# Will this change to a Trainium2 kernel pass its check?

The kernel runs 3 model parts in a row (pe, gru, lumina) on the 8 cores of one Trainium2 chip. It is written with Tile and Bass and kept as a source tree under src/, which a build step joins into one file. The check builds it, runs it in the instruction-level simulator with the race detector on, and compares the outputs with a reference. The source before the change passes.

## The change

~~~diff
--- a/src/common/arena.py
+++ b/src/common/arena.py
@@ -12,8 +12,6 @@
         self.used = used
     def __getitem__(self, name):
         self.used.add(name)
-        return super().__getitem__(name)
-    def read(self, name):
         return super().__getitem__(name)
 class Arena:
     def __init__(self, nc):
--- a/src/gru/load.py
+++ b/src/gru/load.py
@@ -26,5 +26,5 @@
         k["gb_ol"].append(stream.load(sp, t["gb_ol"][32 * g : 32 * g + 32, :], ins["gru_b_o"][at : at + c.OUT_W].partition_broadcast(32)))
     return k
 def last_rows(nc, t, stream):
-    return [stream.load(nc.sync, t["gxl"][32 * g : 32 * g + 32, :], t.read("y_g")[64:96, c.OUT_W * (g % 2) : c.OUT_W * (g % 2) + c.OUT_W]) for g in range(4)]
+    return [stream.load(nc.sync, t["gxl"][32 * g : 32 * g + 32, :], t["y_g"][64:96, c.OUT_W * (g % 2) : c.OUT_W * (g % 2) + c.OUT_W]) for g in range(4)]
 
--- a/src/gru/out.py
+++ b/src/gru/out.py
@@ -25,7 +25,8 @@
     v = nc.vector
     for ticket in tk["gb_o"] + tk["gb_ol"] + tk["gxl"]:
         stream.need(v, ticket)
-    s.rs.up(v.tensor_tensor(out=t["gyp"][:, :], in0=t.read("y_g")[0:64, 0:768], in1=t["gb_o"][:, :], op=ALU.add))
+    s.y0.wait(v, 1)
+    s.rs.up(v.tensor_tensor(out=t["gyp"][:, :], in0=t["y_g"][0:64, 0:768], in1=t["gb_o"][:, :], op=ALU.add))
     s.rs.up(v.tensor_tensor(out=t["gxl"][:, :], in0=t["gxl"][:, :], in1=t["gb_ol"][:, :], op=ALU.add))
 def add_early(nc, a, t, s):
     s.rs.wait(nc.vector, 1)
--- a/src/gru/section.py
+++ b/src/gru/section.py
@@ -8,19 +8,21 @@
 FREES = (5, 11, 17, 19)
 def section(tc, a, t, k, ins, stream, tk, every):
     nc = tc.nc
-    s = Sems(tc, "g", own="ho fin", pe="pb pt pr pz pn pe pl dn fm ht bt", act="r z n hl da kp", dve="dv h t1 t2 zh om on hm yp yl fy y st fi fo hr rs",
+    s = Sems(tc, "g", own="ho fin", pe="pb pt pr pz pn pe pl dn fm ht bt yr", act="r z n hl da kp y0", dve="y1 dv h t1 t2 zh om on hm yp yl fy y st fi fo hr rs",
              pool="rv rp")
     done = {}
     a.used.clear()
     with tc.tile_critical(name="gru", done=done):
-        tk["gxl"] = load.last_rows(nc, t, stream)
         e = iter(range(mlp.M))
         for b in range(3):
             drive.all_rows(nc, a, t, s, stream, tk, b)
         drive.first_state(nc, a, t, k, s, stream, tk)
         for b in range(3, 6):
             drive.all_rows(nc, a, t, s, stream, tk, b)
-        down_e(nc, a, t, s, e, 5)
+        s.da.wait(nc.tensor, 2)
+        s.dv.wait(nc.tensor, 3)
+        mlp.turn_back(nc, a, t, k, s)
+        down_e(nc, a, t, s, e, 3)
         for gate in (0, 2, 1):
             drive.share(nc, a, t, s, stream, tk, 0, gate)
         for step in range(c.STEPS):
@@ -39,18 +41,10 @@
             recur.turn_state(nc, a, t, k, s, step, "on")
             down_e(nc, a, t, s, e, 2 if step + 1 < c.STEPS else 0)
         out.last(nc, a, t, s)
-        tk |= {"lw_o": [], "lw_gu": []}
-        for part in range(3):
-            s.dn.wait(nc.sync, part + 1)
-            tk["lw_o"] += l_load.w_o(nc, t, ins, stream, part)
-            if part < 2:
-                s.hm.wait(nc.sync, 2 * part + 3)
-                tk["lw_gu"].append(l_load.gate_up(nc, t, ins, stream, part))
-        s.dn.wait(nc.sync, 4)
-        tk |= l_load.rows(nc, t, every, stream)
         recur.store_rest(nc, a, t, s, 0)
         for b in (1, 3, 5):
             drive.store_all(nc, a, t, s, b)
+        mlp.store_rows(nc, a, t, s, 0)
         for step in range(c.STEPS):
             if step:
                 recur.keep(nc, t, s, step)
@@ -62,6 +56,19 @@
         recur.store_main(nc, a, t, s, 0)
         for b in (0, 2, 4):
             drive.store_all(nc, a, t, s, b)
+        mlp.store_rows(nc, a, t, s, 1)
+        s.y0.wait(nc.sync, 1)
+        s.y1.wait(nc.sync, 1)
+        tk["gxl"] = load.last_rows(nc, t, stream)
+        tk |= {"lw_o": [], "lw_gu": []}
+        for part in range(3):
+            s.dn.wait(nc.sync, part + 1)
+            tk["lw_o"] += l_load.w_o(nc, t, ins, stream, part)
+            if part < 2:
+                s.hm.wait(nc.sync, 2 * part + 3)
+                tk["lw_gu"].append(l_load.gate_up(nc, t, ins, stream, part))
+        s.dn.wait(nc.sync, 4)
+        tk |= l_load.rows(nc, t, every, stream)
         for step in range(c.STEPS):
             recur.products(nc, a, t, s, step)
             recur.store_main(nc, a, t, s, step + 1)
--- a/src/pe/front.py
+++ b/src/pe/front.py
@@ -7,19 +7,19 @@
 def names(op, *numbers):
     return " ".join(f"{op}{n}" for n in numbers)
 LAST = attention.PER * len(attention.BLOCKS)
-PE = """H14 T0 H8 T1 H5 c0 H3 T2 B K0 c1 T3 Q0 c2 T4 x0 V0 c3 T5 c4 T6 K1 c5 T7 T8 y0 K2 T9 x1 V1 k0 q0
+PE = """H6 A H8 T0 H8 T1 H5 c0 H3 T2 B K0 c1 T3 Q0 c2 T4 x0 V0 c3 T5 c4 T6 K1 c5 T7 T8 y0 K2 T9 x1 V1 k0 q0
         K3 x2 V2a x3 V2b k1 k2 s0 Q1a V3a s1 s2 w0 Q1b k3 s3 w1 V3b y1 q1 s4 w2 V4 w3 s5 w4 s6 w5 Q2a s7 s8 w6 Q2b
         s9 w7 y2 s10 w8 q2 s11 w9
         """ + " ".join(f"s{n + 2} w{n}" for n in range(10, LAST - 2)) + f" w{LAST - 2} w{LAST - 1}"
 ACT = "T0 T1 c0 W T2 B K0 c1 T3 Q0 c2 T4 V0 c3 T5 c4 T6 K1 c5 T7 T8 K2 T9 V1 K3 V2 e0 e1 e2 Q1 e3 V3 e4 V4 e5 e6 e7 Q2 " + names("e", *range(8, LAST))
-DVE = """S0 G0 N0 S1 G1 S2 N1 G2 A W N2 S3 G3 S4 N3 G4 S5 x0 N4 G5 S6 X0 N5 G6 S7 N6 G7 S8 N7 G8 S9 N8 G9 y0 x1 N9
+DVE = """S0 G0 A N0 S1 G1 S2 N1 G2 W N2 S3 G3 S4 N3 G4 S5 x0 N4 G5 S6 X0 N5 G6 S7 N6 G7 S8 N7 G8 S9 N8 G9 y0 x1 N9
          Y0 X1 x2 k0 x3 X2 q0 X3 Z0 k1 k2 k3 y1 q1 Y1 Z1 d0 y2 Y2 Z2 q2 d1 d2 d3 d4"""
 POOL = "R0 R1 D0 R2 D1 R3 D2 R4 D3 R5 D4 R6 D5 R7 R8 R9"
 TURNS = Turns(pe=PE, act=ACT, dve=DVE)
 UNIT = {"K": 0, "Q": 1, "k": 0, "q": 1, "x": 0, "y": 1, "X": 0, "Y": 1}
 def section(tc, a, t, k, ins, stream):
     nc, tk = tc.nc, {}
-    s = Sems(tc, "pf", own="ws fg fin", pe="bm tr ct pj rt nr pv st2 po fl qt", act="be ht cs qb vv ex ln qs",
+    s = Sems(tc, "pf", own="ws fg fin", pe="gt bm tr ct pj rt nr pv st2 po fl qt", act="be ht cs qb vv ex ln qs",
              dve="vec st ag hr t1 qc ro sq nk kb bd cl fm rc nd", pool="ve rs cd bz")
     def pe(order):
         for op, i, part in steps(order):
@@ -30,6 +30,8 @@
                 ln_a.transpose(nc, a, t, k, s, i)
             elif op == "B":
                 ln_a.biases(nc, a, t, s, stream, tk)
+            elif op == "A":
+                ln_a.turn_vectors(nc, a, t, s, stream, tk)
             elif op == "H":
                 warm(nc, a, t, i, 7)
             elif op in "xy":
@@ -70,7 +72,7 @@
             elif op == "N":
                 ln_a.normalize(nc, t, s, i)
             elif op == "A":
-                ln_a.gain(nc, t, s, stream, tk)
+                ln_a.gain(nc, a, t, s)
             elif op == "W":
                 ln_a.scale_weights(nc, t, s, stream, tk, nc.vector, range(4, 8))
             elif op in "xy":
@@ -95,11 +97,11 @@
     with tc.tile_critical(name="pe_front", done=done):
         tk.update(l_load.cond(nc, t, ins, stream))
         tk.update(load.first(nc, t, ins, stream))
-        load.tables(nc, t, ins, stream, tk, nc.gpsimd, 0)
+        for j in range(2):
+            load.tables(nc, t, ins, stream, tk, nc.gpsimd, j)
         pe("H6 M")
         mod.silu(nc, a, t, s)
         nc.scalar.preload_act_table_set("natural_log_exp_and_others")
-        load.tables(nc, t, ins, stream, tk, nc.scalar, 1)
         tk.update(load.second(nc, t, s, ins, stream, tk))
         tk.update(l_load.modulation(nc, t, ins, stream))
         s.bz.up(nc.gpsimd.memset(t["bvrow"][:, :], 0.0))
--- a/src/pe/ln_a.py
+++ b/src/pe/ln_a.py
@@ -3,14 +3,22 @@
 from src.pe import config as c
 AF = mybir.ActivationFunctionType
 ALU = mybir.AluOpType
-def gain(nc, t, s, stream, tk):
-    stream.need(nc.vector, tk["gb"][0])
-    s.vec.up(nc.vector.tensor_copy(t["gain"][:, :], t["gb_a"][:, 0, :]))
+def turn_vectors(nc, a, t, s, stream, tk):
+    for j, ticket in enumerate(tk["gb"]):
+        stream.need(nc.tensor, ticket)
+        for ch in range(c.K):
+            last = nc.tensor.matmul(a.bank(5, 1, at=8 * j + ch), lhsT=t["gb_row"][:, j, ch :: c.K], rhs=t["ones"][0:1, 0:1], start=True, stop=True, skip_group_check=True)
+    s.gt.up(last)
+def gain(nc, a, t, s):
+    s.gt.wait(nc.vector, 1)
+    nc.vector.tensor_copy(t["gain"][:, :], a.bank(5, 8))
+    s.vec.up(nc.vector.tensor_copy(t["gb_a"][:, :], a.bank(5, 8, at=8)))
 def biases(nc, a, t, s, stream, tk):
     pe = nc.tensor
-    for ticket in [tk["gb"][1]] + tk["w"] + tk["b"]:
+    for ticket in tk["w"] + tk["b"]:
         stream.need(pe, ticket)
-    b_a, one = t["gb_a"][:, 1, :], t["ones"][0:1, 0:1]
+    s.vec.wait(pe, 1)
+    b_a, one = t["gb_a"], t["ones"][0:1, 0:1]
     for m in range(2):
         for ch in range(c.K):
             pe.matmul(a.bank(6, 1, at=m), lhsT=t["wraw"][:, m, ch, :], rhs=b_a[:, ch : ch + 1], start=ch == 0, stop=False)
--- a/src/pe/load.py
+++ b/src/pe/load.py
@@ -11,7 +11,7 @@
         k["x", i] = stream.load(sp, t["x"][:, i, :], x[:, i, :])
         for m, name in weights.get(i, ()):
             k["w"].append(stream.load(sp, t["wraw"][:, m, :, :], ins[name].rearrange("(p j) n -> p j n", j=8)))
-    k["gb"] = [stream.load(act, t["gb_a"][:, j, :], ins[name].rearrange("(p j) -> p j", j=8)) for j, name in enumerate(("pe_g_a", "pe_b_a"))]
+    k["gb"] = [stream.load(act, t["gb_row"][:, j, :], ins[name][:].partition_broadcast(1)) for j, name in enumerate(("pe_g_a", "pe_b_a"))]
     k["b"] = [stream.load(act, t["braw"][:, j, :], ins[name][:].partition_broadcast(1)) for j, name in enumerate(("pe_b_q", "pe_b_k", "pe_b_v"))]
     return k
 def own_rows(nc, t, ins):
--- a/src/pe/mlp.py
+++ b/src/pe/mlp.py
@@ -35,16 +35,20 @@
     s.dn.wait(nc.vector, i + 1)
     s.xm.wait(nc.vector, 2)
     s.yt.up(nc.vector.scalar_tensor_tensor(t["gxT"][:, ch, :], g_part(a, i), t["vec"][:, 48 + ch : 49 + ch], t["xT"][:, ch, :], ALU.mult, ALU.add))
-def turn_back(nc, a, t, k, s, which):
-    s.ge.wait(nc.tensor, M)
-    for i in which:
-        ch = CHUNKS[i]
-        s.yt.wait(nc.tensor, i + 1)
-        last = nc.tensor.transpose(a.bank_bf(4, 128, rows=slice(0, 96), at=128 * ch), t["gxT"][:, ch, :], k.ident)
-    s.yr.up(last)
-def store_rows(nc, a, t, s):
-    s.yr.wait(nc.scalar, s.yr.count())
-    s.y.up(nc.scalar.copy(t["y_g"][:, :], a.bank_bf(4, 1024, rows=slice(0, 96))))
+ROW_BANKS = (5, 7)
+def turn_back(nc, a, t, k, s):
+    for ch in range(8):
+        last = nc.tensor.transpose(a.bank_bf(ROW_BANKS[ch // 4], 128, rows=slice(0, 96), at=128 * (ch % 4)), t["gxT"][:, ch, :], k.ident)
+        if ch % 4 == 3:
+            s.yr.up(last)
+def store_rows(nc, a, t, s, half):
+    eng = nc.vector if half else nc.scalar
+    s.yr.wait(eng, half + 1)
+    out, ps = t["y_g"][:, 512 * half : 512 * half + 512], a.bank_bf(ROW_BANKS[half], 512, rows=slice(0, 96))
+    if half:
+        s.y1.up(eng.tensor_copy(out, ps))
+    else:
+        s.y0.up(eng.copy(out, ps))
 def down_e(nc, a, t, i):
     for n in range(2):
         last = nc.tensor.matmul(a.bank(6, rows=slice(64 * n, 64 * n + 64)), lhsT=t["hid"][:, i, 96:160], rhs=t["w_down"][:, i, 512 * n : 512 * n + 512], start=i == 0, stop=False, skip_group_check=True)
--- a/src/pe/mlp_section.py
+++ b/src/pe/mlp_section.py
@@ -6,7 +6,7 @@
 from src.pe import ln_m, mlp
 def section(tc, a, t, k, ins, stream, tk, every):
     nc = tc.nc
-    s = Sems(tc, "pm", own="ge yt y fin", pe="mt gt lt lp up dn yr", pool="ld", dve="mc lf lw lc se gm xm lq ls lb lf2")
+    s = Sems(tc, "pm", own="ge yt fin", pe="mt gt lt lp up dn", pool="ld", dve="mc lf lw lc se gm xm lq ls lb lf2")
     done = {}
     a.used.clear()
     with tc.tile_critical(name="pe_mlp", done=done):
@@ -31,10 +31,8 @@
         s.lc.wait(nc.tensor, 1)
         for i in range(8):
             mlp.down_g(nc, a, t, s, stream, tk, i)
-        mlp.turn_back(nc, a, t, k, s, range(8))
         for m in range(mlp.M):
             mlp.gelu(nc, a, t, s, m)
-        mlp.store_rows(nc, a, t, s)
         tables.duplicate(nc, t, s, stream, tk)
         s.gm.up(nc.vector.memset(t["gh0"][:, :], 0.0))
         ln_m.residual(nc, a, t, s)
@@ -47,5 +45,5 @@
         for i in range(8):
             fold.projections(nc, t, s, stream, tk, range(3 * i, 3 * i + 3) if i < 2 else range(i + 4, i + 5))
             mlp.finish_g(nc, a, t, s, i)
-        close(nc, a, s, done, "dve act pe pool", [(s.ge, ["hid"]), (s.yt, ["gxT", 0, 1]), (s.y, ["y_g", 2])], [every])
+        close(nc, a, s, done, "dve act pe pool", [(s.ge, ["hid", 2]), (s.yt, ["gxT", 0, 1])], [every])
 
--- a/src/pe/out.py
+++ b/src/pe/out.py
@@ -2,14 +2,11 @@
 from src.pe import config as c
 def buffers(nc):
     return nc.dram_tensor("y0_g", [c.ROWS - c.FIRST, c.D], BF), nc.dram_tensor("y0_e", [c.FIRST, c.D], BF)
-def sends_g(t, buf):
-    place = lambda rank: buf[:, :].rearrange("(t r i) f -> r t i f", t=6, r=8)[rank]
-    return [(place, t["y_g"][:, :])]
-def sends_e(t, buf):
-    place = lambda rank: buf[:, :].rearrange("(r m) (n f) -> r n m f", r=8, n=2)[rank]
-    return [(place, t["y_e"][:, :])]
-def store_g(nc, bufs, out, here):
-    return nc.sync.dma_start(out=out[c.FIRST :, :], in_=bufs[0][:, :], cond=here)
-def store_e(nc, bufs, out, here):
-    return nc.sync.dma_start(out=out[0 : c.FIRST, :], in_=bufs[1][:, :], cond=here)
+def sends(t, bufs):
+    g = lambda rank: bufs[0][:, :].rearrange("(t r i) f -> r t i f", t=6, r=8)[rank]
+    e = lambda rank: bufs[1][:, :].rearrange("(r m) (n f) -> r n m f", r=8, n=2)[rank]
+    return [(g, t["y_g"][:, :]), (e, t["y_e"][:, :])]
+def store(nc, bufs, out, here):
+    return (nc.sync.dma_start(out=out[c.FIRST :, :], in_=bufs[0][:, :], cond=here),
+            nc.sync.dma_start(out=out[0 : c.FIRST, :], in_=bufs[1][:, :], cond=here))
 
--- a/src/pe/plan.py
+++ b/src/pe/plan.py
@@ -16,7 +16,8 @@
     "vec": ("D", 3136, (128, 64), F32),
     "lbd": ("D", 3776, (128, 8), F32),
     "gain": ("D", 3328, (128, 8), F32),
-    "gb_a": ("D", 3424, (128, 2, 8), BF),
+    "gb_a": ("D", 3424, (128, 8), BF),
+    "gb_row": ("D", 34816, (1, 2, 1024), BF),
     "mv": ("D", 3456, (128, 16, 2), F32),
     "rs": ("D", 3584, (128, 16), F32),
     "beff": ("D", 3648, (128, 4), F32),
--- a/src/schedule.py
+++ b/src/schedule.py
@@ -44,23 +44,22 @@
     mlp_section.section(tc, a, t, k, ins, stream, tk, every)
     tc.no_sync_barrier()
     y0, y1 = pe_out.buffers(nc), gru_out.buffer(nc)
-    to_first(tc, pe_out.sends_g(t, y0[0]), [y0[0][:, :]], "y0")
-    tc.no_sync_barrier()
     def before_norm():
         tc.no_sync_barrier()
         gru_section.section(tc, a, t, k, ins, stream, tk, every)
     arrived = exchange.gather(tc, t["hn_all"][:, :, :, :], t["hn_own"][:, :, :], "R p q i -> S p R q i", hold=True, body=before_norm)
-    order.behind(tc, pe_out.store_g(nc, y0, outs[0], pid == 0), arrived, "as below")
     tc.no_sync_barrier()
-    to_first(tc, pe_out.sends_e(t, y0[1]) + gru_out.sends(t, y1), [y0[1][:, :], y1[:, :]], "y1")
+    to_first(tc, pe_out.sends(t, y0), [x[:, :] for x in y0], "y0")
     flag = l_true_max.load_flag(nc, t)
     def before_heads():
         sections.attend(tc, a, t, k, ins, stream, tk)
         l_true_max.again(tc, a, t, k, flag)
     exchange.scatter(tc, [(t["lrecv"][:, :, :, :], t["lsend"][:, :, :, :])], "R p S n i -> S p R n i", before_heads)
+    to_first(tc, gru_out.sends(t, y1), [y1[:, :]], "y1")
+    tc.no_sync_barrier()
     sections.project(tc, a, t, k, ins, stream, tk)
     arrived = exchange.gather(tc, t["lh2_all"][:, :, :, :], t["lh2_own"][:, :, :], "R p q i -> S p R q i")
-    for store in (pe_out.store_e(nc, y0, outs[0], pid == 0), nc.sync.dma_start(out=outs[1][:, :], in_=y1[:, :], cond=pid == 0)):
+    for store in (*pe_out.store(nc, y0, outs[0], pid == 0), nc.sync.dma_start(out=outs[1][:, :], in_=y1[:, :], cond=pid == 0)):
         order.behind(tc, store, arrived, "output stores run beside the layers' work, not beside the exchanges")
     sums = lambda u, body: exchange.scatter(tc, [(t[f"lpr{u}"][:, :], t[f"lps{u}"][:, :])], "R (S i) f -> S (R i) f", body)
     here = pid == 0, pid_act == 0
~~~

## Review

The diff places a new tile gb_row at offset 34816 of region D in src/pe/plan.py and shrinks gb_a. Its hunk prints only some of the other tiles. Which tiles of region D in this plan cover bytes 34816 to 38912, the 2 x 1024 x 2 bytes of gb_row, and where does y_g lie?

~~~text
$ cat -n src/pe/plan.py | sed -n '1,80p'
1	from src.common.arena import BF, F32, I32
2	PLAN = {
3	    "x": ("A", 0, (128, 10, 1024), BF),
4	    "hT": ("A", 20480, (128, 8, 1280), BF),
5	    "wraw": ("A", 40960, (128, 3, 8, 128), BF),
6	    "wqkv": ("A", 47104, (128, 3, 8, 128), BF),
7	    "hrow0": ("A", 53248, (128, 1024), BF),
8	    "hrow1": ("A", 55296, (128, 1024), BF),
9	    "hrow2": ("D", 30720, (128, 1024), BF),
10	    "qk0": ("A", 57344, (128, 2, 1280), BF),
11	    "csrow": ("A", 62464, (128, 2, 10, 32), BF),
12	    "w_down": ("A", 0, (128, 32, 1024), BF),
13	    "w_up0": ("B", 0, (128, 8, 2048), BF),
14	    "w_up1": ("B", 32768, (128, 8, 2048), BF),
15	    "w_o": ("C", 0, (128, 8, 1024), BF),
16	    "vec": ("D", 3136, (128, 64), F32),
17	    "lbd": ("D", 3776, (128, 8), F32),
18	    "gain": ("D", 3328, (128, 8), F32),
19	    "gb_a": ("D", 3424, (128, 2, 8), BF),
20	    "mv": ("D", 3456, (128, 16, 2), F32),
21	    "rs": ("D", 3584, (128, 16), F32),
22	    "beff": ("D", 3648, (128, 4), F32),
23	    "raw": ("D", 3680, (128, 2, 12), F32),
24	    "ksm": ("D", 3360, (128, 16), F32),
25	    "fm": ("D", 3808, (128, 8), F32),
26	    "flag": ("D", 3840, (1, 1), I32),
27	    "fmx": ("D", 2912, (128, 2, 3), F32),
28	    "cosT": ("D", 4096, (128, 1280), BF),
29	    "sinT": ("D", 6656, (128, 1280), BF),
30	    "Q": ("D", 9216, (128, 1280), BF),
31	    "K": ("D", 11776, (128, 1280), BF),
32	    "csdup": ("D", 19456, (128, 2, 10, 128), BF),
33	    "V": ("D", 14336, (128, 10, 192), BF),
34	    "bvrow": ("D", 18176, (128, 128), BF),
35	    "braw": ("D", 28672, (1, 3, 128), BF),
36	    "sq0": ("D", 25600, (128, 512), BF),
37	    "sq1": ("D", 26624, (128, 512), BF),
38	    "rope_tmp": ("D", 32768, (128, 2, 512), BF),
39	    "PT": ("D", 19456, (128, 3, 1024), BF),
40	    "nmx": ("D", 27648, (128, 10, 2), BF),
41	    "nmT": ("D", 28160, (128, 256), BF),
42	    "rc": ("D", 30720, (128, 2, 256), F32),
43	    "cl": ("D", 61440, (128, 2, 256), F32),
44	    "send": ("D", 34816, (128, 8, 160), BF),
45	    "recv": ("D", 37376, (128, 8, 160), BF),
46	    "xo_g": ("D", 39936, (96, 1024), BF),
47	    "xo_e": ("D", 41984, (128, 512), BF),
48	    "ls_a": ("D", 43008, (128, 1024), BF),
49	    "b_down": ("D", 46848, (1, 1024), BF),
50	    "b_o": ("D", 49152, (1, 1024), BF),
51	    "ls_m": ("D", 53248, (1, 1024), BF),
52	    "xb_g": ("D", 55296, (96, 1024), F32),
53	    "xb_e": ("D", 59392, (128, 512), F32),
54	    "h2T": ("D", 61440, (128, 8, 160), BF),
55	    "ones": ("D", 64000, (128, 128), BF),
56	    "vrow": ("D", 64256, (64, 128), BF),
57	    "hid": ("D", 4096, (128, 32, 160), BF),
58	    "lb_o": ("D", 19456, (1, 1024), BF),
59	    "xT": ("D", 19456, (128, 8, 96), F32),
60	    "tmp_e": ("D", 16640, (128, 512), F32),
61	    "h2_g": ("D", 25600, (96, 1024), BF),
62	    "h2_e": ("D", 27648, (128, 512), BF),
63	    "y_g": ("D", 28672, (96, 1024), BF),
64	    "y_e": ("D", 30720, (128, 512), BF),
65	}
~~~

The printed plan answers both points: gb_row shares bytes 34816 to 38912 with send (34816 to 37376) and recv (37376 to 39936), and y_g lies at 28672 of D. In src/schedule.py, whose hunk the diff shows, which sections and exchanges stand between the front's loads and the later uses, and in which order?

~~~text
$ cat -n src/schedule.py | sed -n '1,80p'
1	from src.common import exchange, order
2	from src.common.arena import Arena
3	from src.common.consts import Consts
4	from src.common.first import to_first
5	from src.common.sems import Sems
6	from src.common.stream import Stream
7	from src.gru import out as gru_out
8	from src.gru import section as gru_section
9	from src.gru.plan import PLAN as GRU_PLAN
10	from src.lumina import attention_true_max as l_true_max
11	from src.lumina import mod, sections
12	from src.lumina import out as l_out
13	from src.lumina.plan import EARLY as LUMINA_EARLY
14	from src.lumina.plan import PLAN as LUMINA_PLAN
15	from src.pe import attention_true_max, back, front, load, mlp_section
16	from src.pe import out as pe_out
17	from src.pe.plan import PLAN as PE_PLAN
18	def run(tc, ins, outs):
19	    nc = tc.nc
20	    Sems.start()
21	    a = Arena(nc)
22	    k = Consts(tc, a)
23	    t = a.place(PE_PLAN)
24	    a.place(LUMINA_EARLY)
25	    a.place(GRU_PLAN)
26	    a.place(LUMINA_PLAN)
27	    nc.vector.memset(t["ones"][:, :], 1.0)
28	    nc.vector.memset(t["V"][:, :, 64:128], 1.0)
29	    k.early(nc)
30	    k.sums(nc)
31	    tc.no_sync_barrier()
32	    stream = Stream(tc)
33	    def before_mix():
34	        tk = front.section(tc, a, t, k, ins, stream)
35	        tc.no_sync_barrier()
36	        load.own_rows(nc, t, ins)
37	        pid = nc.sync.partition_id()
38	        tc.no_sync_barrier()
39	        attention_true_max.again(tc, a, t, k)
40	        return tk, (pid, nc.scalar.partition_id())
41	    tk, (pid, pid_act) = exchange.scatter(tc, [(t["recv"][:, :, :], t["send"][:, :, :])], body=before_mix)
42	    back.section(tc, a, t, k, ins, stream, tk)
43	    every = mod.gather(tc, t)
44	    mlp_section.section(tc, a, t, k, ins, stream, tk, every)
45	    tc.no_sync_barrier()
46	    y0, y1 = pe_out.buffers(nc), gru_out.buffer(nc)
47	    to_first(tc, pe_out.sends_g(t, y0[0]), [y0[0][:, :]], "y0")
48	    tc.no_sync_barrier()
49	    def before_norm():
50	        tc.no_sync_barrier()
51	        gru_section.section(tc, a, t, k, ins, stream, tk, every)
52	    arrived = exchange.gather(tc, t["hn_all"][:, :, :, :], t["hn_own"][:, :, :], "R p q i -> S p R q i", hold=True, body=before_norm)
53	    order.behind(tc, pe_out.store_g(nc, y0, outs[0], pid == 0), arrived, "as below")
54	    tc.no_sync_barrier()
55	    to_first(tc, pe_out.sends_e(t, y0[1]) + gru_out.sends(t, y1), [y0[1][:, :], y1[:, :]], "y1")
56	    flag = l_true_max.load_flag(nc, t)
57	    def before_heads():
58	        sections.attend(tc, a, t, k, ins, stream, tk)
59	        l_true_max.again(tc, a, t, k, flag)
60	    exchange.scatter(tc, [(t["lrecv"][:, :, :, :], t["lsend"][:, :, :, :])], "R p S n i -> S p R n i", before_heads)
61	    sections.project(tc, a, t, k, ins, stream, tk)
62	    arrived = exchange.gather(tc, t["lh2_all"][:, :, :, :], t["lh2_own"][:, :, :], "R p q i -> S p R q i")
63	    for store in (pe_out.store_e(nc, y0, outs[0], pid == 0), nc.sync.dma_start(out=outs[1][:, :], in_=y1[:, :], cond=pid == 0)):
64	        order.behind(tc, store, arrived, "output stores run beside the layers' work, not beside the exchanges")
65	    sums = lambda u, body: exchange.scatter(tc, [(t[f"lpr{u}"][:, :], t[f"lps{u}"][:, :])], "R (S i) f -> S (R i) f", body)
66	    here = pid == 0, pid_act == 0
67	    sums(0, lambda: sections.first_tile(tc, a, t, k, stream, tk))
68	    sections.second_tile(tc, a, t, k, stream, tk)
69	    l_out.send(tc, t, 0, lambda: sections.finish(tc, a, t, k, 0))
70	    sums(1, lambda: sections.second_down(tc, a, t, k, stream, tk))
71	    l_out.send(tc, t, 1, lambda: sections.finish(tc, a, t, k, 1))
72	    for u in range(2):
73	        l_out.store(nc, t, outs[2], u, here)
~~~

The result shows exchange.scatter at line 41 with recv and send as its pair and before_mix as its body, in which front.section runs. As gb_row lies over both, what in src/common/exchange.py clears, reads or writes recv or send, and can a remote core write recv before the body ends?

~~~text
$ cat -n src/common/exchange.py | sed -n '1,70p'
1	ALL = [list(range(8))]
2	def nothing():
3	    return None
4	def scatter(tc, pairs, pattern="R p S f -> S p R f", body=nothing):
5	    with tc.collective(replica_groups=ALL, shared_outs=[r for r, _ in pairs], sems=len(pairs)) as cc:
6	        made = body()
7	        for (recv, send), sem in zip(pairs, cc.sems):
8	            n = cc.remote_dma_broadcast_einops(recv, send, remote_sem=sem, rearrange=pattern)
9	            cc.wait_inc(sem, n, acquire=[recv])
10	    return made
11	def gather(tc, recv, send, pattern="R p f -> S p R f", hold=False, body=nothing):
12	    with tc.collective(replica_groups=ALL, shared_outs=[recv], sems=1) as cc:
13	        body()
14	        n = cc.remote_dma_broadcast_einops(recv, send, remote_sem=cc.sems[0], repeat=pattern)
15	        return cc.wait_inc(cc.sems[0], n, acquire=[recv], block_collective=hold)
16	def publish(tc, sends, wholes, stream="outputs", body=nothing):
17	    with tc.collective(replica_groups=ALL, shared_outs=wholes, sems=1, stream=stream) as cc:
18	        body()
19	        n = 0
20	        for recv, send, pattern, sizes in sends:
21	            n += cc.remote_dma_broadcast_einops(recv, send, remote_sem=cc.sems[0], repeat=pattern, sizes=sizes)
22	        cc.wait_inc(cc.sems[0], n, acquire=wholes)
~~~

The result shows that the collective is entered with recv in shared_outs before the body runs, and the broadcast is issued after it; those lines do not show when peers may write. Where do the libraries and their semantics define collective and shared_outs, so that the point at which remote writes become allowed can be read?

~~~text
$ grep -rnE shared_outs lib/concourse
(library or docs, not printed)
~~~

The grep named shared_outs as a parameter of collective at line 2271 of lib/concourse/tile.py, and uses of it at 2429 and 2445. The same question decides gb_row over recv: at entry, is there a barrier or announcement to the peers, and which earlier local accesses does it wait for?

~~~text
$ cat -n lib/concourse/tile.py | sed -n '2325,2404p'
(library or docs, not printed)
~~~

Those lines describe the collective starting its barrier at construction, with, outside HBM pairs, the first step alone high priority and carrying the shared APs, and the body's first operation waiting on the last step. How do the lines from 2405 on build that first signal: on which engine, and does it depend on local accesses that come later, such as gb_row in the body?

~~~text
$ cat -n lib/concourse/tile.py | sed -n '2405,2484p'
(library or docs, not printed)
~~~

Those lines show the first signal as a gpsimd remote semaphore update in a high priority block at construction, ahead of the body. What does lib/concourse/tile.py from 2485 on attach to it for shared_outs, and do the lines refuse a local write to those bytes in the body or merely order accesses made earlier?

~~~text
$ cat -n lib/concourse/tile.py | sed -n '2485,2555p'
(library or docs, not printed)
~~~

The exchange lines leave it open how bytes are shared between gb_row, send and recv in Tile's eyes. The diff also edits src/common/arena.py, where __getitem__ records used names and read does not. How does Arena place tiles, and how are their accesses handed to Tile for ordering?

~~~text
$ cat -n src/common/arena.py | sed -n '1,75p'
1	from concourse import mybir
2	BF = mybir.dt.bfloat16
3	F32 = mybir.dt.float32
4	I32 = mybir.dt.int32
5	SIZE = {BF: 2, F32: 4, I32: 4}
6	REGIONS = {"A": (0, 65536), "B": (65536, 65536), "C": (131072, 16384), "D": (147456, 65344)}
7	TOTAL = 212800
8	BANK = 512
9	class Tensors(dict):
10	    def __init__(self, used):
11	        super().__init__()
12	        self.used = used
13	    def __getitem__(self, name):
14	        self.used.add(name)
15	        return super().__getitem__(name)
16	    def read(self, name):
17	        return super().__getitem__(name)
18	class Arena:
19	    def __init__(self, nc):
20	        self.nc = nc
21	        base = -(-nc.sbuf_base // 32) * 32
22	        self.slab = nc.alloc_sbuf_tensor("arena_slab", [128, TOTAL], mybir.dt.uint8)
23	        self.base = base
24	        self.pairs = [nc.alloc_psum_tensor(f"banks{2 * i}{2 * i + 1}", [128, 2 * BANK], F32) for i in range(4)]
25	        self.used = set()
26	        self.t = Tensors(self.used)
27	    def place(self, plan):
28	        for name, (region, offset, shape, dtype) in plan.items():
29	            start, room = REGIONS[region]
30	            size = SIZE[dtype]
31	            for n in shape[1:]:
32	                size *= n
33	            assert offset % 32 == 0 and offset + size <= room, (name, offset, size, room)
34	            assert name not in self.t, name
35	            self.t[name] = self.nc.alloc_sbuf_tensor_at(name, list(shape), dtype, offset=self.base + start + offset)
36	        return self.t
37	    def bank(self, i, cols=BANK, rows=slice(0, 128), at=0):
38	        start = BANK * (i % 2) + at
39	        assert start + cols <= 2 * BANK
40	        self.used.add(i // 2)
41	        return self.pairs[i // 2][rows, start : start + cols]
42	    def bank_bf(self, i, cols=2 * BANK, rows=slice(0, 128), at=0):
43	        return self.bank(i, cols // 2, rows, at // 2).bitcast(BF)
44	    def whole(self, *names):
45	        out = []
46	        for n in names:
47	            x = self.pairs[n] if isinstance(n, int) else dict.__getitem__(self.t, n)
48	            out.append(x[tuple(slice(None) for _ in x.shape)])
49	        return out
50	    def touched(self, *but):
51	        names = [n for n in self.used if n not in but]
52	        return self.whole(*sorted(names, key=str))
~~~

Outside HBM pairs, tile.py lines 2480 to 2491 release the shared APs with the entry signal and show no refusal for body accesses; arena.py places tiles at fixed offsets, and recording is by name. For gb_row over recv and y_g living into the gru section: which tiles over all of src start at offsets 20000 to 39999 of region D?

~~~text
$ grep -rnE '": \("D", [23][0-9]{4},' src
src/pe/plan.py:9:    "hrow2": ("D", 30720, (128, 1024), BF),
src/pe/plan.py:35:    "braw": ("D", 28672, (1, 3, 128), BF),
src/pe/plan.py:36:    "sq0": ("D", 25600, (128, 512), BF),
src/pe/plan.py:37:    "sq1": ("D", 26624, (128, 512), BF),
src/pe/plan.py:38:    "rope_tmp": ("D", 32768, (128, 2, 512), BF),
src/pe/plan.py:40:    "nmx": ("D", 27648, (128, 10, 2), BF),
src/pe/plan.py:41:    "nmT": ("D", 28160, (128, 256), BF),
src/pe/plan.py:42:    "rc": ("D", 30720, (128, 2, 256), F32),
src/pe/plan.py:44:    "send": ("D", 34816, (128, 8, 160), BF),
src/pe/plan.py:45:    "recv": ("D", 37376, (128, 8, 160), BF),
src/pe/plan.py:46:    "xo_g": ("D", 39936, (96, 1024), BF),
src/pe/plan.py:61:    "h2_g": ("D", 25600, (96, 1024), BF),
src/pe/plan.py:62:    "h2_e": ("D", 27648, (128, 512), BF),
src/pe/plan.py:63:    "y_g": ("D", 28672, (96, 1024), BF),
src/pe/plan.py:64:    "y_e": ("D", 30720, (128, 512), BF),
src/gru/plan.py:6:    "gtr": ("D", 27136, (128, 6, 64), BF),
src/gru/plan.py:7:    "gb_ol": ("D", 27904, (128, 384), BF),
src/gru/plan.py:8:    "gxT": ("D", 38656, (128, 8, 96), BF),
src/gru/plan.py:11:    "gdn": ("D", 25600, (97, 768), BF),
src/lumina/plan.py:27:    "lwqkv": ("D", 31744, (128, 6, 576), BF),
src/lumina/plan.py:43:    "hn_all": ("D", 22528, (128, 8, 6, 32), BF),
~~~

The list shows gb_row under send, recv, lwqkv (31744 to 38656) and the start of gxT (38656 to 40192), and no tile starting within y_g's 28672 to 30720 except braw. Still open: does the race detector compare peers' writes into recv with local accesses made between the entry's release and the acquire, and does the build refuse these? Which docs lines treat that?

~~~text
$ grep -rnE 'shared_outs|race detector|remote (write|dma).*(race|order)|same engine|own engine' docs
(library or docs, not printed)
~~~

The docs lines say, in the part on pool reuse, that a signal which lets peers write a tile has to name it, and elsewhere that unordered accesses of two engines to the same PSUM bank and quadrant are reported; they printed no refusal of a body access to recv. For turn_vectors on bank 5 and turn_back on banks 5 and 7: which lines use those banks in src/pe and src/gru?

~~~text
$ grep -rnE 'bank(_bf)?\((5|7|c\.|[A-Za-z_]+[^0-9,]*,?)|BANK[A-Z_]* = ' src
src/pe/proj.py:6:    return a.bank(n, rows=slice(0, 96)) if own == "g" else a.bank(2)
src/pe/mlp.py:6:UP_BANKS = (0, 1, 4, 5)
src/pe/mlp.py:15:    ps = a.bank(UP_BANKS[m % 4], 160)
src/pe/mlp.py:21:    s.ge.up(nc.scalar.activation(t["hid"][:, m, :], a.bank(UP_BANKS[m % 4], 160), AF.Gelu_apprx_tanh, bias=t["vec"][:, 16 + m : 17 + m]))
src/pe/mlp.py:57:            last = nc.tensor.matmul(a.bank(bank, rows=slice(64 * n, 64 * n + 64)), lhsT=t["ones"][0:1, 0:64], rhs=t[x][:, 512 * n : 512 * n + 512], start=bank == 1, stop=True, skip_group_check=True)
src/pe/attention_true_max.py:20:                ps = a.bank(h, w)
src/pe/attention_true_max.py:37:                nc.tensor.matmul(a.bank(pair + h, Q, at=Q * kt), lhsT=t["K"][head(h), 128 * j : 128 * j + 128], rhs=t["Q"][head(h), q], start=True, stop=False)
src/pe/attention_true_max.py:38:                nc.tensor.matmul(a.bank(pair + h, Q, at=Q * kt), lhsT=t["ones"][row, :], rhs=t["nmT"][row, :], start=False, stop=True)
src/pe/attention_true_max.py:40:        nc.scalar.activation(p, a.bank(pair, 1024), AF.Exp, scale=c.SCALE)
src/pe/attention_true_max.py:44:                nc.tensor.matmul(a.bank(bank, Q, at=Q * h), lhsT=t["V"][:, j, 64 * h : 64 * h + 128], rhs=p[:, 512 * h + Q * kt : 512 * h + Q * kt + Q],
src/pe/attention_true_max.py:48:        nc.vector.reciprocal(rc, a.bank(bank, Q, rows=head(1 - h), at=Q * h))
src/pe/attention_true_max.py:50:        attend.weigh(nc, out, cut(a.bank(bank, Q, rows=head(h), at=Q * h)), cut(rc))
src/pe/ln_a.py:55:    ps, h = a.bank_bf(i % 2), t[f"hrow{i % 3}"]
src/pe/ln_a.py:61:    ps = a.bank_bf(i % 2).rearrange("p (c r) -> p c r", c=c.K)
src/pe/attention.py:29:            last = nc.tensor.matmul(a.bank(pair_of(n) + h, Q, at=Q * kt), lhsT=t["K"][head(h), 128 * j : 128 * j + 128], rhs=t["Q"][head(h), q], start=True, stop=True, skip_group_check=True)
src/pe/attention.py:36:    s.ex.up(nc.scalar.activation(t["PT"][:, n % 3, :], a.bank(pair_of(n), 1024), AF.Exp, bias=t["ksm"][:, BIAS + u : BIAS + u + 1], scale=c.SCALE))
src/pe/attention.py:63:        s.cl.up(v.tensor_scalar(cl[head(h)], a.bank(bank, Q, rows=head(1 - h), at=Q * h), FLOOR, None, ALU.max))
src/pe/attention.py:79:        s.nd.up(attend.weigh(nc, out, cut(a.bank(bank, Q, rows=head(h), at=Q * h)), cut(rc[head(h)])))
src/pe/qkv.py:8:BANK = (2, 3, 2, 3, 7, 6, 2)
src/pe/qkv.py:9:TURN_BANK = (4, 5, 4, 7, 7, 6, 7)
src/pe/qkv.py:12:V_BANK = 6
src/pe/qkv.py:51:        last = nc.tensor.matmul(a.bank(BANK[m], n), lhsT=t["wqkv"][:, col, ch, :], rhs=t["hT"][:, ch, at : at + n], start=ch == 0, stop=ch == c.K - 1, skip_group_check=True)
src/pe/qkv.py:58:    s.qb.up(nc.scalar.activation(t["qk0"][:, col, at : at + n], a.bank(BANK[m], n), AF.Identity, bias=t["beff"][:, col : col + 1]))
src/pe/qkv.py:64:    s.rt.up(nc.tensor.matmul(a.bank(TURN_BANK[m], n), lhsT=k.rot, rhs=t["qk0"][:, col, at : at + n], start=True, stop=True, skip_group_check=True))
src/pe/qkv.py:72:    s.t1.up(nc.vector.tensor_tensor(out=tmp, in0=a.bank(TURN_BANK[m], n), in1=t["sinT"][:, cols], op=ALU.mult))
src/pe/qkv.py:88:    s.nr.up(nc.tensor.matmul(a.bank(BANK[m], n), lhsT=k.head_mean, rhs=t[f"sq{m % 2}"][:, 0:n], start=True, stop=True, skip_group_check=True))
src/pe/qkv.py:92:    s.nk.up(nc.vector.tensor_reduce(out=t["ksm"][:, at : at + 1], in_=a.bank(BANK[m], n), axis=AX.X, op=ALU.max))
src/pe/qkv.py:113:        ps = a.bank(V_BANK, 128, at=128 * i)
src/pe/qkv.py:122:    s.vv.up(nc.scalar.copy(out, a.bank(V_BANK, 256).rearrange("p (n x d) -> p n x d", n=2, x=2)))
src/gru/drive.py:3:BLOCK, BANKS = 384, (0, 1, 2, 5, 7, 3)
src/gru/drive.py:19:    out = a.bank(BANKS[b], BLOCK, rows=slice(0, 96))
src/gru/drive.py:26:    src, out = a.bank(BANKS[b], BLOCK, rows=slice(0, 96)), driven(t, BLOCK * b, BLOCK)[0:96]
src/gru/drive.py:41:        pe.matmul(a.bank(gate, c.W, rows(g)), lhsT=t["gsel"][:, step, :], rhs=driven(t, c.D * gate + c.W * g, c.W), start=True, stop=gate == 2, skip_group_check=True)
src/gru/recur.py:17:            out = a.bank(gate, c.W, rows(g), at=c.W if gate == 2 else 0)
src/gru/recur.py:24:    s.r.up(nc.scalar.activation(t["gr"][:, :], a.bank(R, c.W), AF.Sigmoid))
src/gru/recur.py:27:    s.z.up(nc.scalar.activation(t["gz"][:, :], a.bank(Z, c.W), AF.Sigmoid))
src/gru/recur.py:36:    s.t1.up(v.tensor_tensor(out=t["gt"][:, :], in0=a.bank(N, c.W, at=c.W), in1=t["gr"][:, :], op=ALU.mult))
src/gru/recur.py:38:    s.t2.up(v.tensor_tensor(out=t["gt"][:, :], in0=a.bank(N, c.W), in1=t["gt"][:, :], op=ALU.add))
src/gru/out.py:12:            last = nc.tensor.matmul(a.bank(bank, w, rows=slice(0, 64)), lhsT=t["gtr"][:, q, :], rhs=t["gw_o"][:, q, at : at + w], start=q == 0, stop=q == c.K - 1)
src/gru/out.py:34:        s.yp.up(nc.vector.tensor_tensor(out=t["gyp"][:, at : at + w], in0=a.bank(bank, w, rows=slice(0, 64)), in1=t["gyp"][:, at : at + w], op=ALU.add))
(64 lines in all)
~~~

The grep shows bank 5 as TURN_BANK in qkv.py, and drive blocks 3 and 4 on banks 5 and 7, which the diff's da and dv waits address; 64 lines matched, 40 printed. In src/gru/section.py, where do the vector engine's y_g add, the stores and the sync engine's gxl load stand, and can that order block?

~~~text
$ cat -n src/gru/section.py | sed -n '1,80p'
1	from src.common.sems import Sems, close
2	from src.common.warm import warm
3	from src.gru import config as c
4	from src.gru import drive, load, out, recur
5	from src.lumina import fold, ln
6	from src.lumina import load as l_load
7	from src.pe import mlp
8	FREES = (5, 11, 17, 19)
9	def section(tc, a, t, k, ins, stream, tk, every):
10	    nc = tc.nc
11	    s = Sems(tc, "g", own="ho fin", pe="pb pt pr pz pn pe pl dn fm ht bt", act="r z n hl da kp", dve="dv h t1 t2 zh om on hm yp yl fy y st fi fo hr rs",
12	             pool="rv rp")
13	    done = {}
14	    a.used.clear()
15	    with tc.tile_critical(name="gru", done=done):
16	        tk["gxl"] = load.last_rows(nc, t, stream)
17	        e = iter(range(mlp.M))
18	        for b in range(3):
19	            drive.all_rows(nc, a, t, s, stream, tk, b)
20	        drive.first_state(nc, a, t, k, s, stream, tk)
21	        for b in range(3, 6):
22	            drive.all_rows(nc, a, t, s, stream, tk, b)
23	        down_e(nc, a, t, s, e, 5)
24	        for gate in (0, 2, 1):
25	            drive.share(nc, a, t, s, stream, tk, 0, gate)
26	        for step in range(c.STEPS):
27	            for gate in (0, 2, 1):
28	                recur.state_share(nc, a, t, s, stream, tk, step, gate)
29	            if step + 1 < c.STEPS:
30	                drive.share(nc, a, t, s, stream, tk, step + 1, 0)
31	                down_e(nc, a, t, s, e, 1)
32	                drive.share(nc, a, t, s, stream, tk, step + 1, 2)
33	                warm(nc, a, t, 1)
34	            else:
35	                out.early(nc, a, t, s, stream, tk)
36	            recur.turn_state(nc, a, t, k, s, step, "zh")
37	            if step + 1 < c.STEPS:
38	                drive.share(nc, a, t, s, stream, tk, step + 1, 1)
39	            recur.turn_state(nc, a, t, k, s, step, "on")
40	            down_e(nc, a, t, s, e, 2 if step + 1 < c.STEPS else 0)
41	        out.last(nc, a, t, s)
42	        tk |= {"lw_o": [], "lw_gu": []}
43	        for part in range(3):
44	            s.dn.wait(nc.sync, part + 1)
45	            tk["lw_o"] += l_load.w_o(nc, t, ins, stream, part)
46	            if part < 2:
47	                s.hm.wait(nc.sync, 2 * part + 3)
48	                tk["lw_gu"].append(l_load.gate_up(nc, t, ins, stream, part))
49	        s.dn.wait(nc.sync, 4)
50	        tk |= l_load.rows(nc, t, every, stream)
51	        recur.store_rest(nc, a, t, s, 0)
52	        for b in (1, 3, 5):
53	            drive.store_all(nc, a, t, s, b)
54	        for step in range(c.STEPS):
55	            if step:
56	                recur.keep(nc, t, s, step)
57	            recur.gates(nc, a, t, s, step)
58	            recur.store_rest(nc, a, t, s, step + 1)
59	        for ticket in tk["gh0"]:
60	            stream.need(nc.vector, ticket)
61	        s.h.up(nc.vector.tensor_copy(t["gh"][:, :], t["gh0"][:, :]))
62	        recur.store_main(nc, a, t, s, 0)
63	        for b in (0, 2, 4):
64	            drive.store_all(nc, a, t, s, b)
65	        for step in range(c.STEPS):
66	            recur.products(nc, a, t, s, step)
67	            recur.store_main(nc, a, t, s, step + 1)
68	            if step == 3:
69	                out.residuals(nc, t, s, stream, tk)
70	        out.add_last(nc, a, t, s)
71	        s.yl.wait(nc.vector, 1)
72	        ln.stats(nc, t, s, t["gyl"][:, :])
73	        out.add_early(nc, a, t, s)
74	        down_e(nc, a, t, s, e, 5)
75	        ln.mix(nc, a, t, k, s, 2)
76	        ln.unmix(nc, a, t, s, 2)
77	        ln.rstd(nc, t, k, s)
78	        ln.normalize_first(nc, t, s)
79	        down_e(nc, a, t, s, e, 5)
80	        ln.transpose(nc, a, t, k, s, t["lh1"], 2, 3)
~~~

The printed section is the source before the change, with the gxl load at line 16 and out.residuals at line 69; the diff puts the two y_g stores ahead of out.residuals and the gxl load behind waits for y0 and y1, so no cycle shows in these lines; the add's sources and later down_e counts were not all read. The weightiest finding is gb_row over recv. Does the check report an unordered remote write there?

## Verdict

1. The change loads both vectors into gb_row at D 34816. Two rows of 1024 two-byte values end at 38912. plan.py:44-45 puts send at 34816 to 37376 and recv at 37376 to 39936, so pe_b_a's tail, 37376 to 38912 on partition 0, lies inside recv.
2. Before, gb_a lay at 3424, outside recv.
3. schedule.py:41 runs front.section as the body of scatter. exchange.py:5-6 opens the collective with recv in shared_outs before the body. tile.py:2480-2491 issues the entry signal at construction with high priority, releasing recv. It announces recv as free before gb_row is loaded and read.
4. Once all cores have signalled, a faster peer that has finished its body may broadcast into recv. The gt and vec semaphores are local and order none of this; wait_inc at exchange.py:9 comes after the body. The load into gb_row and the PE reads thus have no order with remote writes: a data race. No refusal of such an access was seen.
5. gru: drive blocks 3 and 4 use banks 5 and 7; da 2 and dv 3 likely cover them. y_g at 28672 to 30720 meets no other tile that the grep printed except braw. The sync engine's y0 and y1 waits likely do not block.
6. Open: the down_e count lowered from 5 to 3, the residual add's y1 order, and the output exchanges. Step 4 weighs most.

Forecast: data race.

## The check

~~~text
tile_stack_pe_gru_lumina.py: 50 modules, 2257 lines
E   concourse.bass_interp.WorkerRaceCondition: Worker process crashed during simulation: 1 (exit code 1), 3 (exit code 1), 4 (exit code 1), 5 (exit code 1), 6 (exit code 1), 7 (exit code 1), 8 (exit code 1)
E   Worker 1 raised bass_rust.RaceCondition: Multi-core race on timed_kernel/recv_149: prior op issued by core 0, current op issued by core 1 (detected on core 0)
E   WRITE(timed_kernel/recv_149) without proper synchronization with prior op READ(timed_kernel/gb_row_123) which is core 0 PE instruction #22, but this WRITE is only synchronized with core 0 PE instructions through #0.
E   Prior Instruction I-466 :  PE Matmult wait:S[load_Activation_2]>=16 out=[dt.float32@banks45_set+520:[[1024, 128], [1, 1]]] in=[dt.bfloat16@timed_kernel/ones_159_set:[[128, 1], [1, 1]], dt.bfloat16@timed_kernel/gb_row_123_set+1024:[[2048, 1], [8, 128]]] start_tensor_calc=True stop_tensor_calc=True tile_size=(32, 128) tile_position=(0, 0)  layer=timed_kernel
E   Current Instruction I-2044 :  PL RemoteDMABroadcastHostgenTriggerAnt wait:S[monotonic_255]>=R[Pool_monotonic_255_cnt] out=[dt.bfloat16@timed_kernel/recv_149_set:[[1280, 128], [1, 1280]]] in=[dt.bfloat16@timed_kernel/send_148_set:[[1280, 128], [1, 1280]]] contiguous_bytes=320 remote_sem=101 remote_sem_name=collective_0_88 local_sem_update=SyncUpdate(sync_type='semaphore', id=226, ant_name='DMAHOSTGEN1_88', update_mode='sem-add-imm', update_value=16, update_reg=None) src_stride_d=320 src_stride_i=262144 src_stride_j=0 dst_stride_s=320 dst_stride_i=262144 dst_stride_j=0 dim_i=128 dim_j=1 dst_shared=False cce=0 cce_dtype=0 replica_group_size=8 port_peer_only=False  layer=timed_kernel
E   Prior READ AP: PhysicalAccessPattern(ap=[[2048, 1], [8, 128]], offset=1024, dtype=dt.bfloat16, dynamic_ap_info=None, memref='timed_kernel/gb_row_123', memsetref='timed_kernel/gb_row_123_set', shape_register=None, bass_ap=None)
E   Current WRITE AP: PhysicalAccessPattern(ap=[[1280, 128], [1, 160]], offset=160, dtype=dt.bfloat16, dynamic_ap_info=None, memref='timed_kernel/recv_149', memsetref='timed_kernel/recv_149_set', shape_register=None, bass_ap=None)
E   Shadow view of prior READ:88
E   Shadow view of current WRITE:801
E   Prior Instruction Traceback:
E     File "test_sim_stack_pe_gru_lumina.py", line 1161, in test_tile_stack_pe_gru_lumina
E       _rtest()
E     File "test_sim_stack_pe_gru_lumina.py", line 867, in test_tile_stack_pe_gru_lumina
E       _ret = tile_stack_pe_gru_lumina_kernel(tc, ins, outs)
E     File "src/main.py:8, in tile_stack_pe_gru_lumina_kernel
E       schedule__run(tc, ins, outs)
E     File "src/schedule.py:41, in schedule__run
E       tk, (pid, pid_act) = common_exchange__scatter(tc, [(t["recv"][:, :, :], t["send"][:, :, :])], body=before_mix)
E     File "src/common/exchange.py:6, in common_exchange__scatter
E       made = body()
E     File "src/schedule.py:34, in before_mix
E       tk = pe_front__section(tc, a, t, k, ins, stream)
E     File "src/pe/front.py:109, in pe_front__section
E       pe(pe_front__PE)
E     File "src/pe/front.py:34, in pe
E       pe_ln_a__turn_vectors(nc, a, t, s, stream, tk)
E     File "src/pe/ln_a.py:10, in pe_ln_a__turn_vectors
E       last = nc.tensor.matmul(a.bank(5, 1, at=8 * j + ch), lhsT=t["gb_row"][:, j, ch :: pe_config__K], rhs=t["ones"][0:1, 0:1], start=True, stop=True, skip_group_check=True)
E   Current Instruction Traceback:
E     File "test_sim_stack_pe_gru_lumina.py", line 1161, in test_tile_stack_pe_gru_lumina
E       _rtest()
E     File "test_sim_stack_pe_gru_lumina.py", line 867, in test_tile_stack_pe_gru_lumina
E       _ret = tile_stack_pe_gru_lumina_kernel(tc, ins, outs)
E     File "src/main.py:8, in tile_stack_pe_gru_lumina_kernel
E       schedule__run(tc, ins, outs)
E     File "src/schedule.py:41, in schedule__run
E       tk, (pid, pid_act) = common_exchange__scatter(tc, [(t["recv"][:, :, :], t["send"][:, :, :])], body=before_mix)
E     File "src/common/exchange.py:8, in common_exchange__scatter
E       n = cc.remote_dma_broadcast_einops(recv, send, remote_sem=sem, rearrange=pattern)
E     File "concourse/tile.py", line 989, in remote_dma_broadcast_einops
E     File "concourse/bass.py", line 830, in remote_dma_broadcast_einops
E   (The other workers' errors are in this exception's `raised`, and on stderr.)
1 failed
~~~

## Finding the cause

The check answers that the race is real: the PE read of gb_row (instruction I-466) against the peer's write to recv (I-2044). A free home for gb_row is needed. Which tiles in src/lumina/plan.py lie in region D and which belong to EARLY, so that bytes live during the front are known?

~~~text
$ grep -rnE '": \("[A-D]", |PLAN|EARLY' src/lumina/plan.py
2:EARLY = {
3:    "w_mod": ("A", 0, (128, 12, 1152), BF),
4:    "modv": ("D", 14336, (65, 384), F32),
5:    "bmod": ("D", 64512, (65, 384), BF),
6:    "lvrow": ("D", 18688, (12, 128), BF),
7:    "condb": ("D", 18944, (128, 12), BF),
8:    "lwraw": ("C", 0, (128, 12, 576), BF),
9:    "lgrow": ("C", 13824, (3, 128), BF),
10:    "lcs": ("C", 14080, (128, 2, 2, 32), BF),
11:    "lcsdup": ("C", 14336, (128, 2, 2, 128), BF),
12:    "modrow": ("C", 15360, (72, 128), F32),
13:    "cosL": ("C", 15872, (128, 256), BF),
14:    "sinL": ("D", 18944, (128, 256), BF),
15:    "modT": ("D", 15104, (128, 72), F32),
16:    "scaleT": ("D", 15392, (128, 72), F32),
17:    "modb": ("D", 15680, (128, 72), BF),
18:    "lbias": ("D", 3904, (128, 16), F32),
19:    "lgv": ("D", 3968, (128, 4), F32),
20:    "lraw": ("D", 4000, (128, 12), F32),
21:    "lmv": ("D", 4064, (128, 4), F32),
22:    "lbv": ("D", 64512, (1, 192), BF),
23:    "lgp": ("D", 64256, (1, 128), BF),
24:    "lgs": ("D", 3008, (1, 4), BF),
25:    "lsb": ("D", 2944, (128, 4), F32),
26:    "lflag": ("D", 2976, (1, 1), I32),
27:    "lwqkv": ("D", 31744, (128, 6, 576), BF),
29:PLAN = {
30:    "lw_oa": ("A", 0, (128, 8, 1536), BF),
31:    "lw_ob": ("A", 24576, (128, 4, 1536), BF),
32:    "lw_gate": ("B", 0, (128, 12, 512), BF),
33:    "lw_up": ("B", 12288, (128, 12, 512), BF),
34:    "lw_down": ("A", 36864, (128, 4, 1536), BF),
35:    "mod2": ("D", 4096, (128, 384), F32),
36:    "mod3": ("D", 5632, (128, 384), F32),
37:    "mod4": ("D", 7168, (128, 384), F32),
38:    "mod5": ("D", 8704, (128, 384), F32),
39:    "lt32": ("D", 10240, (128, 384), F32),
40:    "lxm": ("D", 11776, (128, 384), F32),
41:    "lh1": ("D", 15872, (128, 384), BF),
42:    "hn_own": ("A", 36864, (128, 6, 32), BF),
(72 lines in all)
~~~

The bytes of Q and K in the printed plan, 9216 to 14336 of D, are long enough for gb_row's 4096, if nothing writes them before gain has waited for turn_vectors. Which engine writes Q and K in src/pe/qkv.py, and after which waits?

~~~text
$ cat -n src/pe/qkv.py | sed -n '44,100p'
44	def project(nc, a, t, s, turns, m, part=""):
45	    col, at, n, _ = unit(m)
46	    s.ws.wait(nc.tensor, 8)
47	    s.ht.wait(nc.tensor, (at + n) // 128)
48	    freed(nc, s, turns, BEFORE.get(m))
49	    s.vv.wait(nc.tensor, 5 if m == 5 else 0)
50	    for ch in range(4 if part == "b" else 0, 4 if part == "a" else c.K):
51	        last = nc.tensor.matmul(a.bank(BANK[m], n), lhsT=t["wqkv"][:, col, ch, :], rhs=t["hT"][:, ch, at : at + n], start=ch == 0, stop=ch == c.K - 1, skip_group_check=True)
52	    if part != "a":
53	        s.pj.up(last)
54	def add_bias(nc, a, t, s, turns, m):
55	    col, at, n, _ = unit(m)
56	    s.be.wait(nc.scalar, 1)
57	    s.pj.wait(nc.scalar, count(turns, "pe", "KQ", m))
58	    s.qb.up(nc.scalar.activation(t["qk0"][:, col, at : at + n], a.bank(BANK[m], n), AF.Identity, bias=t["beff"][:, col : col + 1]))
59	def rotate(nc, a, t, k, s, turns, m):
60	    col, at, n, _ = unit(m)
61	    s.qb.wait(nc.tensor, count(turns, "act", "KQ", m))
62	    s.cs.wait(nc.tensor, 6)
63	    freed(nc, s, turns, TURN_BEFORE.get(m))
64	    s.rt.up(nc.tensor.matmul(a.bank(TURN_BANK[m], n), lhsT=k.rot, rhs=t["qk0"][:, col, at : at + n], start=True, stop=True, skip_group_check=True))
65	def combine(nc, a, t, s, turns, m):
66	    col, at, n, name = unit(m)
67	    cols, turn = slice(at, at + n), count(turns, "dve", "kq", m)
68	    q, tmp = t["qk0"][:, col, cols], t["rope_tmp"][:, turn % 2, 0:n]
69	    s.cs.wait(nc.vector, 6)
70	    s.ro.wait(nc.vector, turn - 2)
71	    s.rt.wait(nc.vector, count(turns, "pe", "kq", m))
72	    s.t1.up(nc.vector.tensor_tensor(out=tmp, in0=a.bank(TURN_BANK[m], n), in1=t["sinT"][:, cols], op=ALU.mult))
73	    s.qc.up(nc.vector.tensor_tensor(out=q, in0=q, in1=t["cosT"][:, cols], op=ALU.mult))
74	    s.qc.wait(nc.vector, turn)
75	    s.ro.up(nc.vector.tensor_tensor(out=t[name][:, cols], in0=q, in1=tmp, op=ALU.add))
76	MARGIN = 1 + 1 / 64
77	K_ALL, Q_UNITS, OTHER, BIAS, LARGER = 4, 5, 8, 11, 14
78	def square(nc, t, s, turns, m):
79	    col, at, n, _ = unit(m)
80	    q = t["qk0"][:, col, at : at + n]
81	    s.qb.wait(nc.vector, count(turns, "act", "KQ", m))
82	    if m > 1:
83	        s.nr.wait(nc.vector, count(turns, "pe", "xy", m - 2))
84	    s.sq.up(nc.vector.tensor_tensor(out=t[f"sq{m % 2}"][:, 0:n], in0=q, in1=q, op=ALU.mult))
85	def norms(nc, a, t, k, s, turns, m):
86	    n = unit(m)[2]
87	    s.sq.wait(nc.tensor, count(turns, "dve", "xy", m))
88	    s.nr.up(nc.tensor.matmul(a.bank(BANK[m], n), lhsT=k.head_mean, rhs=t[f"sq{m % 2}"][:, 0:n], start=True, stop=True, skip_group_check=True))
89	def maximum(nc, a, t, s, turns, m):
90	    n, at = unit(m)[2], (Q_UNITS if m % 2 else 0) + m // 2
91	    s.nr.wait(nc.vector, count(turns, "pe", "xy", m))
92	    s.nk.up(nc.vector.tensor_reduce(out=t["ksm"][:, at : at + 1], in_=a.bank(BANK[m], n), axis=AX.X, op=ALU.max))
93	def bound(nc, t, s, turns, u):
94	    v, x = nc.vector, t["ksm"]
95	    s.nk.wait(v, count(turns, "dve", "XY", 2 * u + 1))
96	    step = lambda inst: s.kb.wait(v, s.kb.up(inst))
97	    first = K_ALL if u == 0 else Q_UNITS + u
98	    n = Q_UNITS + u + 1 - first
99	    if u == 0:
100	        s.nk.wait(v, max(count(turns, "dve", "XY", m) for m in (0, 2, 4, 6)))
~~~

The diff's hunks of src/pe/front.py show only part of the section. Which steps does the vector engine run, which loads and memsets are issued in the section, and does the closing call report the tiles by their recorded names?

~~~text
$ cat -n src/pe/front.py | sed -n '52,131p'
52	                ln_a.scale_weights(nc, t, s, stream, tk, nc.scalar, range(4))
53	            elif op == "T":
54	                ln_a.evacuate(nc, a, t, s, i)
55	            elif op == "B":
56	                ln_a.store_biases(nc, a, t, s)
57	            elif op == "c":
58	                qkv.store_block(nc, a, t, s, i)
59	            elif op == "V":
60	                qkv.store_values(nc, a, t, s, i)
61	            elif op == "e":
62	                attention.exponentials(nc, a, t, s, i)
63	            else:
64	                qkv.add_bias(nc, a, t, s, TURNS, 2 * i + UNIT[op])
65	    def dve(order):
66	        for op, i, _ in steps(order):
67	            m = 2 * i + UNIT.get(op, 0)
68	            if op == "S":
69	                ln_a.stats(nc, t, s, stream, tk, i)
70	            elif op == "G":
71	                ln_a.aggregate(nc, t, s, i)
72	            elif op == "N":
73	                ln_a.normalize(nc, t, s, i)
74	            elif op == "A":
75	                ln_a.gain(nc, a, t, s)
76	            elif op == "W":
77	                ln_a.scale_weights(nc, t, s, stream, tk, nc.vector, range(4, 8))
78	            elif op in "xy":
79	                qkv.square(nc, t, s, TURNS, m)
80	            elif op in "XY":
81	                qkv.maximum(nc, a, t, s, TURNS, m)
82	            elif op == "Z":
83	                qkv.bound(nc, t, s, TURNS, i)
84	            elif op == "d":
85	                attention.divide(nc, a, t, k, s, i)
86	            else:
87	                qkv.combine(nc, a, t, s, TURNS, m)
88	    def pool(order):
89	        for op, i, _ in steps(order):
90	            if op == "R":
91	                ln_a.rstd(nc, t, k, s, i)
92	            else:
93	                qkv.duplicate(nc, t, s, stream, tk, i)
94	    done = {}
95	    a.used.clear()
96	    attention_true_max.expect_to_skip(tc)
97	    with tc.tile_critical(name="pe_front", done=done):
98	        tk.update(l_load.cond(nc, t, ins, stream))
99	        tk.update(load.first(nc, t, ins, stream))
100	        for j in range(2):
101	            load.tables(nc, t, ins, stream, tk, nc.gpsimd, j)
102	        pe("H6 M")
103	        mod.silu(nc, a, t, s)
104	        nc.scalar.preload_act_table_set("natural_log_exp_and_others")
105	        tk.update(load.second(nc, t, s, ins, stream, tk))
106	        tk.update(l_load.modulation(nc, t, ins, stream))
107	        s.bz.up(nc.gpsimd.memset(t["bvrow"][:, :], 0.0))
108	        pool(POOL)
109	        pe(PE)
110	        act(ACT)
111	        dve(DVE)
112	        attention.report(nc, a, t, s)
113	        s.pv.wait(nc.sync, 5)
114	        s.pj.wait(nc.sync, 7)
115	        tk["w_mod"].append(l_load.w_mod(nc, t, ins, stream, 2))
116	        s.ro.wait(nc.sync, 7)
117	        tk["w_down"] = load.down(nc, t, ins, stream, range(6, 8))
118	        close(nc, a, s, done, "dve act pe pool", [(s.fg, ["flag", "send"])])
119	    return tk
~~~

The lines show combine on the vector engine writing K and Q, with its first step k0 later than A in the diff's DVE, and a call of close at the end. EARLY shows no D tile of lumina between 4080 and 14336 in the printed part. Which tiles over src start below 14000 in D and might cover 9216 to 13312?

~~~text
$ grep -rnE '": \("D", ([4-9][0-9]{3}|1[0-3][0-9]{3}),' src
src/pe/plan.py:29:    "cosT": ("D", 4096, (128, 1280), BF),
src/pe/plan.py:30:    "sinT": ("D", 6656, (128, 1280), BF),
src/pe/plan.py:31:    "Q": ("D", 9216, (128, 1280), BF),
src/pe/plan.py:32:    "K": ("D", 11776, (128, 1280), BF),
src/pe/plan.py:58:    "hid": ("D", 4096, (128, 32, 160), BF),
src/lumina/plan.py:20:    "lraw": ("D", 4000, (128, 12), F32),
src/lumina/plan.py:21:    "lmv": ("D", 4064, (128, 4), F32),
src/lumina/plan.py:35:    "mod2": ("D", 4096, (128, 384), F32),
src/lumina/plan.py:36:    "mod3": ("D", 5632, (128, 384), F32),
src/lumina/plan.py:37:    "mod4": ("D", 7168, (128, 384), F32),
src/lumina/plan.py:38:    "mod5": ("D", 8704, (128, 384), F32),
src/lumina/plan.py:39:    "lt32": ("D", 10240, (128, 384), F32),
src/lumina/plan.py:40:    "lxm": ("D", 11776, (128, 384), F32),
~~~

The same lines leave open whether Q or K has a writer beyond combine, and whether attention or the skip path writes there early. Which lines of src name the tiles Q and K, or reach a tile through a variable name?

~~~text
$ grep -rnE 't\["(Q|K)"\]|t\[name\]|t\[f"|t\[x\]|"(Q|K)"' src/pe
src/pe/config.py:9:GROUPS = {"K": ((0, 256), (256, 512), (768, 256), (1024, 256)), "Q": ((0, 256), (256, 512), (768, 512))}
src/pe/mlp.py:17:        last = pe.matmul(ps, lhsT=t[f"w_up{half}"][:, ch, at : at + 128], rhs=t["h2T"][:, ch, :], start=ch == 0, stop=ch == c.K - 1)
src/pe/mlp.py:61:            last = nc.tensor.matmul(a.bank(bank, rows=slice(64 * n, 64 * n + 64)), lhsT=t["ones"][0:1, 0:64], rhs=t[x][:, 512 * n : 512 * n + 512], start=bank == 1, stop=True, skip_group_check=True)
src/pe/front.py:19:UNIT = {"K": 0, "Q": 1, "k": 0, "q": 1, "x": 0, "y": 1, "X": 0, "Y": 1}
src/pe/attention_true_max.py:21:                nc.tensor.matmul(ps, lhsT=t["Q"][head(h), at : at + 128], rhs=t["K"][head(h), key : key + w], start=True, stop=True)
src/pe/attention_true_max.py:37:                nc.tensor.matmul(a.bank(pair + h, Q, at=Q * kt), lhsT=t["K"][head(h), 128 * j : 128 * j + 128], rhs=t["Q"][head(h), q], start=True, stop=False)
src/pe/plan.py:31:    "Q": ("D", 9216, (128, 1280), BF),
src/pe/plan.py:32:    "K": ("D", 11776, (128, 1280), BF),
src/pe/ln_a.py:59:    s.hr.up(norm.normalize(nc, t[f"hrow{i % 3}"][:, :], t["x"][:, i, :], t["mv"][:, i, 0:1], t["rs"][:, i : i + 1]))
src/pe/ln_a.py:63:    ps, h = a.bank_bf(i % 2), t[f"hrow{i % 3}"]
src/pe/attention.py:18:    units = (group("Q", BLOCKS[b]), group("K", 256 * (n % PER)))
src/pe/attention.py:29:            last = nc.tensor.matmul(a.bank(pair_of(n) + h, Q, at=Q * kt), lhsT=t["K"][head(h), 128 * j : 128 * j + 128], rhs=t["Q"][head(h), q], start=True, stop=True, skip_group_check=True)
src/pe/attention.py:32:    u = group("Q", BLOCKS[n // PER]) // 2
src/pe/load.py:35:        k["w_up", half] = [stream.load(nc.sync, t[f"w_up{half}"][:, 2 * m : 2 * m + 2, :], w_up[:, 2 * m : 2 * m + 2, 2048 * half : 2048 * half + 2048]) for m in range(4)]
src/pe/load.py:36:    k["row"] = {x: stream.load(nc.sync, t[x][:, :], ins[f"pe_{x}"][:].partition_broadcast(1)) for x in ("b_o", "ls_m", "b_down")}
src/pe/qkv.py:14:    name = "Q" if m % 2 else "K"
src/pe/qkv.py:17:    return 2 * max(g for g, (at, _) in enumerate(c.GROUPS[name]) if at <= row) + (name == "Q")
src/pe/qkv.py:75:    s.ro.up(nc.vector.tensor_tensor(out=t[name][:, cols], in0=q, in1=tmp, op=ALU.add))
src/pe/qkv.py:84:    s.sq.up(nc.vector.tensor_tensor(out=t[f"sq{m % 2}"][:, 0:n], in0=q, in1=q, op=ALU.mult))
src/pe/qkv.py:88:    s.nr.up(nc.tensor.matmul(a.bank(BANK[m], n), lhsT=k.head_mean, rhs=t[f"sq{m % 2}"][:, 0:n], start=True, stop=True, skip_group_check=True))
~~~

The change to src/pe/ln_a.py lets vec's first increment stand for gain and gb_a together. Which waits do scale_weights, biases and store_biases make, so that gb_row's last read on PE is known to come before every later step that could write Q or K?

~~~text
$ cat -n src/pe/ln_a.py | sed -n '1,66p'
1	from concourse import mybir
2	from src.common import norm
3	from src.pe import config as c
4	AF = mybir.ActivationFunctionType
5	ALU = mybir.AluOpType
6	def turn_vectors(nc, a, t, s, stream, tk):
7	    for j, ticket in enumerate(tk["gb"]):
8	        stream.need(nc.tensor, ticket)
9	        for ch in range(c.K):
10	            last = nc.tensor.matmul(a.bank(5, 1, at=8 * j + ch), lhsT=t["gb_row"][:, j, ch :: c.K], rhs=t["ones"][0:1, 0:1], start=True, stop=True, skip_group_check=True)
11	    s.gt.up(last)
12	def gain(nc, a, t, s):
13	    s.gt.wait(nc.vector, 1)
14	    nc.vector.tensor_copy(t["gain"][:, :], a.bank(5, 8))
15	    s.vec.up(nc.vector.tensor_copy(t["gb_a"][:, :], a.bank(5, 8, at=8)))
16	def biases(nc, a, t, s, stream, tk):
17	    pe = nc.tensor
18	    for ticket in tk["w"] + tk["b"]:
19	        stream.need(pe, ticket)
20	    s.vec.wait(pe, 1)
21	    b_a, one = t["gb_a"], t["ones"][0:1, 0:1]
22	    for m in range(2):
23	        for ch in range(c.K):
24	            pe.matmul(a.bank(6, 1, at=m), lhsT=t["wraw"][:, m, ch, :], rhs=b_a[:, ch : ch + 1], start=ch == 0, stop=False)
25	        pe.matmul(a.bank(6, 1, at=m), lhsT=t["braw"][:, m, :], rhs=one, start=False, stop=True)
26	    row = a.bank(6, 128, rows=slice(0, 1), at=64)
27	    for ch in range(c.K):
28	        pe.matmul(row, lhsT=b_a[:, ch : ch + 1], rhs=t["wraw"][:, 2, ch, :], start=ch == 0, stop=False)
29	    s.bm.up(pe.matmul(row, lhsT=one, rhs=t["braw"][:, 2, :], start=False, stop=True))
30	def store_biases(nc, a, t, s):
31	    s.bm.wait(nc.scalar, 1)
32	    s.bz.wait(nc.scalar, 1)
33	    nc.scalar.copy(t["beff"][:, 0:2], a.bank(6, 2))
34	    s.be.up(nc.scalar.copy(t["bvrow"][0:1, :], a.bank(6, 128, rows=slice(0, 1), at=64)))
35	def scale_weights(nc, t, s, stream, tk, eng, chunks):
36	    s.vec.wait(eng, 1)
37	    for ticket in tk["w"]:
38	        stream.need(eng, ticket)
39	    for ch in chunks:
40	        out, w, g = t["wqkv"][:, :, ch, :], t["wraw"][:, :, ch, :], t["gain"][:, ch : ch + 1]
41	        if eng is nc.scalar:
42	            s.ws.up(eng.activation(out, w, AF.Copy, scale=g))
43	        else:
44	            s.ws.up(eng.tensor_scalar(out, w, g, None, ALU.mult))
45	def stats(nc, t, s, stream, tk, i):
46	    stream.need(nc.vector, tk["x", i])
47	    raw = t["raw"][:, i % 2, :]
48	    for j in range(2):
49	        s.st.up(nc.vector.bn_stats(out=raw[:, 6 * j : 6 * j + 6], in_=t["x"][:, i, 512 * j : 512 * j + 512]))
50	def aggregate(nc, t, s, i):
51	    s.st.wait(nc.vector, 2 * i + 2)
52	    s.ag.up(nc.vector.bn_aggr(out=t["mv"][:, i, :], in_=t["raw"][:, i % 2, :]))
53	def rstd(nc, t, k, s, i):
54	    s.ag.wait(nc.gpsimd, i + 1)
55	    s.rs.up(norm.rstd(nc, t["mv"][:, i, 1:2], t["rs"][:, i : i + 1], k.mhalf[:, 0:1], c.EPS, s.ve))
56	def normalize(nc, t, s, i):
57	    s.rs.wait(nc.vector, i + 1)
58	    s.tr.wait(nc.vector, i - 2)
59	    s.hr.up(norm.normalize(nc, t[f"hrow{i % 3}"][:, :], t["x"][:, i, :], t["mv"][:, i, 0:1], t["rs"][:, i : i + 1]))
60	def transpose(nc, a, t, k, s, i):
61	    s.hr.wait(nc.tensor, i + 1)
62	    s.ht.wait(nc.tensor, i - 1)
63	    ps, h = a.bank_bf(i % 2), t[f"hrow{i % 3}"]
64	    for ch in range(c.K):
65	        last = nc.tensor.transpose(ps[:, 128 * ch : 128 * ch + 128], h[:, ch :: c.K], k.ident)
66	    s.tr.up(last)
~~~

The plan grep shows that during the front the tiles Q and K cover 9216 to 14336 of D; hid and the lumina PLAN tiles there belong to later parts, likely. src/pe shows one writer, combine at qkv.py:75. Does the kernel pass with gb_row at 9216 instead of over send and recv?

The message names core 0's PE matmul from ln_a.py:10 reading gb_row, and core 1's RemoteDMABroadcast from exchange.py:8 writing recv. The change placed gb_row at D 34816, so with 4096 bytes it ends at 38912, while plan.py:45 starts recv at 37376. The collective of schedule.py:41 names recv in shared_outs and its entry signal is issued at construction (tile.py:2480-2491), before the body exchange.py:6 calls; the body holds front.section and so the load and the reads of gb_row. A peer may therefore write recv once every core has signalled entry, and nothing orders that with the reads on core 0. The line of the change that set it off is the gb_row entry in src/pe/plan.py.

~~~diff
--- a/src/pe/plan.py
+++ b/src/pe/plan.py
@@ -17,7 +17,7 @@
     "lbd": ("D", 3776, (128, 8), F32),
     "gain": ("D", 3328, (128, 8), F32),
     "gb_a": ("D", 3424, (128, 8), BF),
-    "gb_row": ("D", 34816, (1, 2, 1024), BF),
+    "gb_row": ("D", 9216, (1, 2, 1024), BF),
     "mv": ("D", 3456, (128, 16, 2), F32),
     "rs": ("D", 3584, (128, 16), F32),
     "beff": ("D", 3648, (128, 4), F32),
~~~

The race on recv goes away: gb_row then lies over Q and the start of K, which combine writes on the vector engine after gain has waited for gt, so after PE's last read. The kernel likely passes, though the gru part's down_e counts and the y1 order were not all read.

~~~text
tile_stack_pe_gru_lumina.py: 50 modules, 2257 lines
Relative error of output 0 in the simulator: 3.136e-03
Relative error of output 1 in the simulator: 4.564e-03
Relative error of output 2 in the simulator: 5.013e-03
1 passed
~~~

## Why

In src/pe/plan.py the change put gb_row at D 34816 to 38912, over send and part of recv, which starts at 37376. src/schedule.py:41 runs front.section in the body of the scatter that names recv in shared_outs, so the PE matmul at src/pe/ln_a.py:10 reads gb_row within that body. The first run raised RaceCondition: core 1's broadcast into recv was synchronized with core 0's PE instructions only through #0, and the read was #22. With gb_row alone moved to 9216 the check passed; the move also took it off send, so the runs alone do not isolate recv, but the message names it.

To carry away: in these runs, the tile bringing in pe_g_a and pe_b_a during the scatter's body raced where it overlapped recv, and held outside recv, as gb_a at 3424 and gb_row at 9216.

Read before the verdict: src/pe/plan.py:1-80, src/schedule.py:1-80, src/common/exchange.py:1-70, lib/concourse/tile.py:2325-2404, lib/concourse/tile.py:2405-2484, lib/concourse/tile.py:2485-2555, src/common/arena.py:1-75, src/gru/section.py:1-80.
